# Will this change to a Trainium2 kernel pass its check?

The kernel runs 3 model parts in a row (vith, stable3, phimoe) on the 8 cores of one Trainium2 chip. It is written with Tile and Bass and kept as a source tree under src/, which a build step joins into one file. The check builds it, runs it in the instruction-level simulator with the race detector on, and compares the outputs with a reference. The source before the change passes.

## The change

~~~diff
--- a/src/common/sections.py
+++ b/src/common/sections.py
@@ -1,10 +1,13 @@
 TILES = {
-    "first": (
+    "vith": (
         "eye low lowT one_row sel cols colf eps st mv rcp upper one_all zero b_qkv row_qkv bcol_a hT xn w_raw w_qkv xs qk v "
         "qkT P w_o w_up w_down own b_o b_down xo got mix mT h2 h2T x1 all2 h2r hid0 hid1 part0 part1 part2 inbox y0 n1 nT row3 "
         "bcol rows4 angles raw3 w3 tmp3 alln hn w_o3 gates gates_f chosen chosen_b count route pick pick_g back gates_all "
-        "chosen_all w_gate0 w_gate1 w_gate1b w_upm cs sn P3a0 P3a1 P3b0 P3b1 part3 qkT3 qk3 v3 mix3 inbox3 mT3 rot turn "
-        "w_dn_b backs "
+        "chosen_all w_gate0 w_gate1 w_gate1b w_upm cs sn qk3 v3 mix3 "
+    ).split(),
+    "first": (
+        "eye low lowT sel eps st mv rcp x1 inbox y0 n1 nT row3 rows4 w3 alln hn w_o3 back cs sn P3a0 P3a1 P3b0 P3b1 part3 "
+        "qkT3 qk3 v3 mix3 inbox3 mT3 rot turn w_dn_b backs "
     ).split(),
     "second": (
         "eye low lowT sel colf eps st mv rcp y0 row3 rows4 w3 hn w_o3 pick w_gate0 w_gate1 w_gate1b w_upm cs sn P3a0 P3a1 "
@@ -14,9 +17,9 @@
 }
 def tiles(k, name):
     return [getattr(k.t, n)[:] for n in TILES[name]] + [p[:] for p in k.pa + k.pd]
-def marked(k, name):
-    k.pe.sem_inc(k.s.mark, 1)
-    return {(k.s.mark, 1): tiles(k, name)}
+def marked(k, name, mark):
+    k.pe.sem_inc(mark, 1)
+    return {(mark, 1): tiles(k, name)}
 def finished(k, name, a, d):
     return {use: tiles(k, name) for use in ((k.s.a_full, a), (k.s.a_free, a), (k.s.d_full, d), (k.s.d_free, d))}
 
--- a/src/common/sems.py
+++ b/src/common/sems.py
@@ -1,7 +1,7 @@
 NAMES = (
     "a_full", "a_free",
     "d_full", "d_free",
-    "mark",
+    "mark_v", "mark_f",
     "cst", "cst_d",
     "colf", "wsc", "wsv",
     "n_st", "n_ag", "n_sd", "n_rs", "n_xn",
@@ -14,7 +14,7 @@
     "r_mix", "r_h20", "r_h21", "r_h22",
     "r_in0", "r_in1", "r_in2", "r_in3", "r_m",
     "r_n1", "r_n2", "r_h", "r_b", "r_res",
-    "r_y00", "r_y01", "r_y10", "r_y11", "r_y20", "r_y21",
+    "r_y00", "r_y01", "r_y02", "r_y10", "r_y11", "r_y20", "r_y21",
     "t_mix", "t_h2", "t_n", "t_h", "t_y", "t_cr",
     "t_p0", "t_p1", "t_p2", "t_q0", "t_q1", "t_m",
     "cr0", "cr2", "hello",
--- a/src/schedule.py
+++ b/src/schedule.py
@@ -8,31 +8,37 @@
 def settle(k):
     s, pool = k.s, k.pool
     vith_sends = (s.t_mix, 2), (s.t_h2, 3), (s.t_n, 2), (s.t_p0, 2), (s.t_p1, 2), (s.t_p2, 2)
-    other_sends = (s.t_q0, 4), (s.t_q1, 4), (s.t_h, 1), (s.t_m, 1), (s.t_y, 8), (s.t_cr, 3), (s.hello, 1)
+    other_sends = (s.t_q0, 4), (s.t_q1, 4), (s.t_h, 1), (s.t_m, 1), (s.t_y, 9), (s.t_cr, 3), (s.hello, 1)
     for sem, n in vith_sends + other_sends:
         pool.wait_ge(sem, SENT * n)
 def store(k, out, src):
     k.nc.sync.dma_start(out=out, in_=src, cond=k.pid == 0)
 def store_rows(k, out, rows, c):
     store(k, *(x.rearrange("(a b c) n -> b a (c n)", b=16, c=c) for x in (out, rows[:, :])))
+def store_group(k, y0, u):
+    store_rows(k, k.outs[0][256 * u : 256 * u + 256, :], y0[u], 4)
+    k.tc.no_sync_barrier()
 def run(k):
     tc, nc, s, outs = k.tc, k.nc, k.s, k.outs
-    y0 = nc.dram_tensor("y0_all", [768, 1280], BF, addr_space="Shared")
+    y0 = [nc.dram_tensor(f"y0_{u}", [256, 1280], BF, addr_space="Shared") for u in range(3)]
     y1 = [nc.dram_tensor(f"y1_{g}", [256, 2560], BF, addr_space="Shared") for g in range(2)]
     y2 = [nc.dram_tensor(f"y2_{i}", [128, 2048], BF, addr_space="Shared") for i in range(2)]
-    done = {(s.r_y00, PAIR_GAIN): [y0[:, :]], (s.r_y01, PAIR_GAIN): [y0[:, :]]}
-    with tc.tile_critical(name="first", done=done):
+    done = {(s.r_y01, PAIR_GAIN): [y0[1][:, :]]}
+    with tc.tile_critical(name="vith", done=done):
         a, d = vith.front(k)
         a, d = vith.attention(k, a, d)
         a, d = vith.owner(k, a, d)
-        a, d = vith.mlp_groups(k, a, d)
+        a, d = vith.mlp_groups(k, a, d, y0[1])
+        done |= marked(k, "vith", s.mark_v)
+    store_group(k, y0, 1)
+    done = {(s.r_y00, PAIR_GAIN): [y0[0][:, :]], (s.r_y02, PAIR_GAIN): [y0[2][:, :]]}
+    with tc.tile_critical(name="first", done=done):
         a, d = stable3.first(k, a, d, y0)
-        done |= marked(k, "first")
-    store_rows(k, outs[0], y0, 4)
-    tc.no_sync_barrier()
+        done |= marked(k, "first", s.mark_f)
+    for u in (2, 0):
+        store_group(k, y0, u)
     done = {(s.r_y10, PAIR_GAIN): [y1[0][:, :]], (s.r_y11, PAIR_GAIN): [y1[1][:, :]]}
     done |= {(s.r_y20, PAIR_GAIN): [y2[0][:, :]], (s.r_y21, PAIR_GAIN): [y2[1][:, :]]}
-    done |= {(s.t_y, 8 * SENT): [y1[1][:, :]]}
     with tc.tile_critical(name="second", done=done):
         a, d = stable3.second(k, a, d, y1[0])
         k.sp.wait_ge(s.t_q1, 4 * SENT)
--- a/src/stable3/order.py
+++ b/src/stable3/order.py
@@ -81,9 +81,8 @@
         return a, vith_order.fold(k, 2, d)
     a, d = pair(k, 0, a, d, v=second_rows, values=second_columns, last=third_rows)
     phimoe_load.late_b(k, d)
-    k.pool.wait_ge(k.s.d_free, d)
-    for u, n in ((1, 2), (0, 1)):
-        vith_finish.send_rows(k, y0, u, n)
+    for u in (2, 0):
+        vith_finish.send_rows(k, y0[u], u, d)
     route.send(k)
     return a, d
 def second(k, a, d, y1):
--- a/src/vith/finish.py
+++ b/src/vith/finish.py
@@ -15,10 +15,10 @@
     k.pool.wait_ge(k.s.d_free, after_d)
     if g == 0:
         credit(k, k.s.cr0)
-def send_rows(k, y0, u, groups):
-    dst = y0[256 * u : 256 * (u + groups), :].rearrange("(i r p) n -> i r p n", r=8, p=16)
-    src = k.t.y0[32 * u : 32 * (u + groups), :]
-    push(k, dst, src, (k.s.r_y00, k.s.r_y01)[u > 0], k.s.t_y, repeat="R (i p) n -> S i R p n", sizes={"i": 2 * groups})
+def send_rows(k, y0, u, after_d):
+    k.pool.wait_ge(k.s.d_free, after_d)
+    dst = y0[:, :].rearrange("(i r p) n -> i r p n", r=8, p=16)
+    push(k, dst, k.t.y0[32 * u : 32 * u + 32, :], (k.s.r_y00, k.s.r_y01, k.s.r_y02)[u], k.s.t_y, repeat="R (i p) n -> S i R p n", sizes={"i": 2})
 def norm_group(k, n, g, after_d):
     u = GROUPS[g]
     rows = slice(32 * u, 32 * u + 32)
--- a/src/vith/order.py
+++ b/src/vith/order.py
@@ -151,7 +151,7 @@
     d = finish.fold_group(k, g, d)
     finish.give_credit(k, g, d)
     return d
-def mlp_groups(k, a, d):
+def mlp_groups(k, a, d, y0):
     for f in range(HID):
         a = mlp.up(k, 0, GROUPS[0], f, a, d)
     weights.combine(k, 6)
@@ -177,6 +177,7 @@
             d = finish.flip_group(k, 7, 0, d)
             for i, *held in sends:
                 mlp.send(k, 1, i, *held)
+            finish.send_rows(k, y0, 1, d)
             route.choose(k, d)
         if f == 2:
             d = route.places(k, d)
~~~

## Review

The diff moves the send of y0[1] into mlp_groups and splits the critical section "first" into "vith" and "first". This look opens src/vith/order.py around that hunk. Which folds, flips and waits stand around the place where the early send_rows is inserted, and what is d there?

~~~text
$ cat -n src/vith/order.py | sed -n '125,200p'
125	    a, d = out_proj.flip_mix(k, a, d)
126	    warm.keep_d(k, d, k.t.qkT[:, 0, :512], 2)
127	    after = a, d
128	    for j in range(1, 4):
129	        weights.combine(k, j)
130	    for cols in (slice(0, 640), slice(640, 960), slice(960, 1280)):
131	        d = out_proj.project(k, cols, d, *after)
132	        last = norm2.part(k, 6, cols, d)
133	    phimoe_load.first(k, d)
134	    norm2.rows(k, 6, last)
135	    norm2.send_first(k, 6)
136	    a = weights.bias(k, a)
137	    a, d = norm2.columns(k, 6, a, d)
138	    norm2.send(k, a, d)
139	    norm2.add_bias(k, 6)
140	    some = k.t.raw3[:, 0, 0].rearrange("p j c -> p (j c)")[:, :512]
141	    warm.keep_d(k, d, some, 12)
142	    warm.table(k, FN.Gelu_apprx_tanh)
143	    for j in range(4, 6):
144	        weights.combine(k, j)
145	    a, d = norm2.first_columns(k, a, d)
146	    k.pe.wait_ge(k.s.a_free, a - 1)
147	    for _ in range(3):
148	        k.pe.matmul(k.pa[a % 2][:, 0, :], k.t.eye[:], some, start=True, stop=True)
149	    return a, d
150	def fold(k, g, d):
151	    d = finish.fold_group(k, g, d)
152	    finish.give_credit(k, g, d)
153	    return d
154	def mlp_groups(k, a, d):
155	    for f in range(HID):
156	        a = mlp.up(k, 0, GROUPS[0], f, a, d)
157	    weights.combine(k, 6)
158	    phimoe_load.middle(k, a)
159	    held = a
160	    for i in range(2):
161	        a, d = mlp.down(k, 0, i, a, d, held)
162	        mlp.send(k, 0, i, a, d)
163	    for f in range(HID):
164	        a = mlp.up(k, 1, GROUPS[1], f, a, d)
165	        if f % 2 == 0:
166	            weights.combine(k, 7 + f // 2)
167	    held = a
168	    sends = []
169	    for i in range(2):
170	        a, d = mlp.down(k, 1, i, a, d, held, None if i else lambda d: fold(k, 0, d))
171	        if i == 0:
172	            finish.norm_group(k, 7, 0, d)
173	        sends.append((i, a, d))
174	    for f in range(HID):
175	        a = mlp.up(k, 2, GROUPS[2], f, a, d)
176	        if f == 0:
177	            d = finish.flip_group(k, 7, 0, d)
178	            for i, *held in sends:
179	                mlp.send(k, 1, i, *held)
180	            route.choose(k, d)
181	        if f == 2:
182	            d = route.places(k, d)
183	    stable3_load.late(k, a)
184	    phimoe_load.middle_b(k)
185	    qkv3.order_tokens(k, 0)
186	    qkv3.prepare(k, a)
187	    d = route.first_pass(k, d)
188	    held = a
189	    for i in range(2):
190	        a, d = mlp.down(k, 2, i, a, d, held)
191	        mlp.send(k, 2, i, a, d)
192	    return a, d
~~~

The early send sits at f == 0 of the third up loop, after norm_group(k, 7, 0, d) and flip_group, with d as flip_group returns it. This look, from the send_rows hunk, opens src/vith/finish.py. Which tile rows does norm_group write, on which engine, and does the d_free wait on the Pool queue cover that write?

~~~text
$ cat -n src/vith/finish.py | sed -n '1,60p'
1	from src.common import norm
2	from src.common.exchange import GAIN, credit, push
3	from src.common.flip import blocks, flip
4	from src.common.fold import fold
5	from src.vith.config import GROUPS
6	def fold_group(k, g, d):
7	    s, T = k.s, k.t
8	    u = GROUPS[g]
9	    rows = slice(32 * u, 32 * u + 32)
10	    k.pe.wait_ge(s.cst_d, 2)
11	    k.dve.wait_ge(s.xo, 2)
12	    add, out = (lambda c, x=x: x[rows, 320 * c : 320 * c + 320] for x in (T.x1, T.y0))
13	    return fold(k, d, T.inbox[:, 1 - g % 2], 0, 320, (s.r_in0, s.r_in1)[g % 2], 2 * GAIN * (g // 2 + 1), add, out)
14	def give_credit(k, g, after_d):
15	    k.pool.wait_ge(k.s.d_free, after_d)
16	    if g == 0:
17	        credit(k, k.s.cr0)
18	def send_rows(k, y0, u, groups):
19	    dst = y0[256 * u : 256 * (u + groups), :].rearrange("(i r p) n -> i r p n", r=8, p=16)
20	    src = k.t.y0[32 * u : 32 * (u + groups), :]
21	    push(k, dst, src, (k.s.r_y00, k.s.r_y01)[u > 0], k.s.t_y, repeat="R (i p) n -> S i R p n", sizes={"i": 2 * groups})
22	def norm_group(k, n, g, after_d):
23	    u = GROUPS[g]
24	    rows = slice(32 * u, 32 * u + 32)
25	    k.dve.wait_ge(k.s.d_free, after_d)
26	    x, out = k.t.y0[rows, :], k.t.n1[rows, :]
27	    norm.root(k, n, rows, norm.part(k, n, x, rows, 1280, range(4)))
28	    norm.center(k, n, x, rows, out)
29	def flip_group(k, n, g, d):
30	    s, T, u = k.s, k.t, GROUPS[g]
31	    rows = slice(32 * u, 32 * u + 32)
32	    out = blocks(k.pd[d % 2], 10, 32)
33	    k.pe.wait_ge(s.n_xn, n + 1)
34	    k.pe.wait_ge(s.d_free, max(d - 1, 0))
35	    flip(k, out, T.n1[:], rows, range(10), 10).then_inc(s.d_full, 1)
36	    k.dve.wait_ge(s.d_full, d + 1)
37	    k.dve.tensor_copy(T.nT[:, g], out).then_inc(s.d_free, 1)
38	    k.pool.wait_ge(s.d_free, d + 1)
39	    push(k, T.alln[:, g], T.nT[:, g], (s.r_n1, s.r_n2)[g], s.t_n, repeat="R p j n -> S p R j n")
40	    return d + 1
~~~

norm_group reads y0 rows and writes n1, not y0; the wait on d_free in its body is on DVE. y0 is written through fold, given T.y0 as out at lines 12 and 13. This look follows the import at line 4. Which engine writes out in fold, and does each d_free increment come after that write?

~~~text
$ cat -n src/common/fold.py | sed -n '1,40p'
1	from src.common.types import OP
2	def chunk(c):
3	    return slice(32 * c, 32 * c + 32)
4	def sums(k, slot, inbox, lo, width, last=True):
5	    for i in range(2):
6	        for c in range(4):
7	            cols = slice(lo + c * width, lo + c * width + width)
8	            op = k.pe.matmul(slot[chunk(c), 0, :width], k.t.sel[:, i, :], inbox[:, i, cols], start=i == 0, stop=i == 1 and last)
9	    return op
10	def fold(k, d, inbox, lo, width, recv, arrivals, add, out):
11	    s, pe, dve, slot = k.s, k.pe, k.dve, k.pd[d % 2]
12	    pe.wait_ge(recv, arrivals)
13	    pe.wait_ge(s.d_free, max(d - 1, 0))
14	    sums(k, slot, inbox, lo, width).then_inc(s.d_full, 1)
15	    dve.wait_ge(s.d_full, d + 1)
16	    for c in range(4):
17	        op = dve.tensor_tensor(out(c), slot[chunk(c), 0, :width], add(c), OP.add)
18	    op.then_inc(s.d_free, 1)
19	    return d + 1
~~~

This look, from the diff hunk of src/stable3/order.py, opens the file around the changed sends. When are fold for groups 1 and 2 made, and what d reaches the sends for u 2 and 0?

~~~text
$ cat -n src/stable3/order.py | sed -n '30,109p'
30	    rows = a
31	    a = qkv.project(k, "v", t, a)
32	    qkv.rotate(k, t, rows)
33	    d = also("v", a, d)[1]
34	    qkv.project(k, "qk", u, a + 1, range(5))
35	    cols = qkv.columns(k, t, a)
36	    if t == 0:
37	        warm.table(k, FN.Exp)
38	    a = rows = qkv.project(k, "qk", u, a + 1, range(5, 10))
39	    a, d = also("qk", a, d)
40	    d = scored = scores(k, t, a, d, cols)
41	    a, d = also("scores", a, d)
42	    qkv.project(k, "v", u, a, range(6))
43	    qkv.rotate(k, u, rows)
44	    d = lifted = attend.lift_tile(k, t, d, scored)
45	    a = qkv.project(k, "v", u, a, range(6, 10))
46	    if t == 2:
47	        phimoe_load.late(k, a)
48	    a = weighed = weights(k, t, a, lifted)
49	    a = cols = qkv.columns(k, u, a)
50	    a, d = also("weights", a, d)
51	    d = mixed = attend.values(k, t, d, weighed)
52	    a, d = also("values", a, d)
53	    d = attend.row_max(k, u, 0, d, cols)
54	    a = flipped = out_proj.flip_mix(k, t, a, mixed)
55	    d = scored = attend.row_max(k, u, 1, d, cols)
56	    a, d = also("mix", a, d)
57	    a, d = chunk(k, t, 0, a, d, flipped)
58	    d = lifted = attend.lift_tile(k, u, d, scored)
59	    if t == 0:
60	        k.act.wait_ge(k.s.t_p0, 2 * SENT)
61	    a, d = chunk(k, t, 1, a, d, flipped)
62	    a = weighed = weights(k, u, a, lifted)
63	    a, d = chunk(k, t, 2, a, d, flipped)
64	    d = mixed = attend.values(k, u, d, weighed)
65	    a, d = chunk(k, t, 3, a, d, flipped)
66	    a = flipped = out_proj.flip_mix(k, u, a, mixed)
67	    a, d = also("last", a, d)
68	    for c in range(4):
69	        a, d = chunk(k, u, c, a, d, flipped)
70	        if t == 0 and c == 0:
71	            qkv.order_tokens(k, 1)
72	    return a, d
73	def first(k, a, d, y0):
74	    def second_rows(a, d):
75	        d = vith_order.fold(k, 1, d)
76	        vith_finish.norm_group(k, 8, 1, d)
77	        return a, d
78	    def second_columns(a, d):
79	        return a, vith_finish.flip_group(k, 8, 1, d)
80	    def third_rows(a, d):
81	        return a, vith_order.fold(k, 2, d)
82	    a, d = pair(k, 0, a, d, v=second_rows, values=second_columns, last=third_rows)
83	    phimoe_load.late_b(k, d)
84	    k.pool.wait_ge(k.s.d_free, d)
85	    for u, n in ((1, 2), (0, 1)):
86	        vith_finish.send_rows(k, y0, u, n)
87	    route.send(k)
88	    return a, d
89	def second(k, a, d, y1):
90	    rows = []
91	    def fold(a, d):
92	        a = finish.fold_rows(k, 0, len(rows), a)
93	        rows.append(a)
94	        if len(rows) == 2:
95	            finish.give_credit(k, a)
96	            phimoe_finish.send_input(k, a)
97	        return a, d
98	    def norm(a, d):
99	        phimoe_norm.root(k, 9, rows)
100	        return a, d
101	    def send(a, d):
102	        phimoe_norm.send(k, 9)
103	        return a, d
104	    a, d = pair(k, 2, a, d, qk=fold, scores=fold, weights=norm, values=send)
105	    finish.send_first(k, y1, rows[1])
106	    return a, d
~~~

fold writes its output rows on DVE and raises d_free after them, and the early send waits for a d from the flip after that fold. Open hazards: whether group 0 is row group 1, the t_y count, semaphores in total, and tiles missing from the two TILES lists. Where are GROUPS, t_y, r_y0, NAMES, TILES, marked, finished and no_sync_barrier used in src/?

~~~text
$ grep -rnE 'GROUPS =|\bt_y\b|r_y0|NAMES|TILES|marked\(|finished\(|no_sync_barrier|PAIR_GAIN|\.mark\b|^def push|SENT =|GAIN =|tile_release|tile_critical' src
src/stable3/finish.py:23:    push(k, dst, k.t.y1[32:64, :], k.s.r_y10, k.s.t_y, repeat="R (i p) n -> S i R p n", sizes={"i": 2})
src/stable3/finish.py:27:    push(k, dst, k.t.y1b[64:96, :], k.s.r_y11, k.s.t_y, repeat="R (i p) n -> S i R p n", sizes={"i": 2})
src/schedule.py:1:from src.common.exchange import PAIR_GAIN, SENT
src/schedule.py:11:    other_sends = (s.t_q0, 4), (s.t_q1, 4), (s.t_h, 1), (s.t_m, 1), (s.t_y, 8), (s.t_cr, 3), (s.hello, 1)
src/schedule.py:23:    done = {(s.r_y00, PAIR_GAIN): [y0[:, :]], (s.r_y01, PAIR_GAIN): [y0[:, :]]}
src/schedule.py:24:    with tc.tile_critical(name="first", done=done):
src/schedule.py:30:        done |= marked(k, "first")
src/schedule.py:32:    tc.no_sync_barrier()
src/schedule.py:33:    done = {(s.r_y10, PAIR_GAIN): [y1[0][:, :]], (s.r_y11, PAIR_GAIN): [y1[1][:, :]]}
src/schedule.py:34:    done |= {(s.r_y20, PAIR_GAIN): [y2[0][:, :]], (s.r_y21, PAIR_GAIN): [y2[1][:, :]]}
src/schedule.py:35:    done |= {(s.t_y, 8 * SENT): [y1[1][:, :]]}
src/schedule.py:36:    with tc.tile_critical(name="second", done=done):
src/schedule.py:42:        done |= finished(k, "second", a, d)
src/common/sections.py:1:TILES = {
src/common/sections.py:16:    return [getattr(k.t, n)[:] for n in TILES[name]] + [p[:] for p in k.pa + k.pd]
src/common/sections.py:17:def marked(k, name):
src/common/sections.py:18:    k.pe.sem_inc(k.s.mark, 1)
src/common/sections.py:19:    return {(k.s.mark, 1): tiles(k, name)}
src/common/sections.py:20:def finished(k, name, a, d):
src/common/exchange.py:2:GAIN = 16
src/common/exchange.py:3:PAIR_GAIN = 32
src/common/exchange.py:4:SENT = 16
src/common/exchange.py:7:def push(k, dst, src, recv, sent, **pattern):
src/common/sems.py:1:NAMES = (
src/common/sems.py:17:    "r_y00", "r_y01", "r_y10", "r_y11", "r_y20", "r_y21",
src/common/sems.py:18:    "t_mix", "t_h2", "t_n", "t_h", "t_y", "t_cr",
src/common/kernel.py:4:from src.common.sems import NAMES
src/common/kernel.py:9:    k.s = SimpleNamespace(**{n: tc.alloc_semaphore(n) for n in NAMES})
src/vith/config.py:1:KT, TILES = 10, 6
src/vith/config.py:3:GROUPS = (1, 2, 0)
src/vith/order.py:10:from src.vith.config import GROUPS, HID, TILES
src/vith/finish.py:21:    push(k, dst, src, (k.s.r_y00, k.s.r_y01)[u > 0], k.s.t_y, repeat="R (i p) n -> S i R p n", sizes={"i": 2 * groups})
src/phimoe/route.py:53:    push(k, k.t.backs[:], k.t.back[:], k.s.r_b, k.s.t_y, repeat="R p n -> S p R n")
src/phimoe/finish.py:6:    push(k, k.t.res[:], k.t.y1[ROWS, :2048], k.s.r_res, k.s.t_y, rearrange="R (i p) (S n) -> S (R p) i n", sizes={"i": 2, "S": 8})
src/phimoe/finish.py:28:    push(k, dst, k.t.y2[:, i], (k.s.r_y20, k.s.r_y21)[i], k.s.t_y, repeat="R p n -> S p R n")
~~~

GROUPS is (1, 2, 0), so group 0 is rows 32 to 63 and the early send takes rows already folded. t_y has pushes at stable3 finish 23 and 27, route 53, phimoe finish 6 and 28, and send_rows. How does push in src/common/exchange.py raise the receive semaphore, and does 32 hold for a transfer of i equal to 2?

~~~text
$ cat -n src/common/exchange.py | sed -n '1,40p'
1	from src.common.types import ALL
2	GAIN = 16
3	PAIR_GAIN = 32
4	SENT = 16
5	def hello(k):
6	    k.pool.remote_sem_update_broadcast(k.s.hello, k.s.t_cr, bir_kernel_barrier=ALL)
7	def push(k, dst, src, recv, sent, **pattern):
8	    k.pool.remote_dma_broadcast_einops(dst, src, recv, sent, **pattern)
9	def scatter_tile(k, inbox, part, recv, sent):
10	    push(k, inbox, part, recv, sent, rearrange="R (S p) n -> S (R p) n")
11	def credit(k, sem):
12	    k.pool.remote_sem_update_broadcast(sem, k.s.t_cr)
~~~

This look, from the schedule.py hunk, opens the rest of the driver. What stands between the critical sections, and what still waits on t_y after the removed entry?

~~~text
$ cat -n src/schedule.py | sed -n '1,70p'
1	from src.common.exchange import PAIR_GAIN, SENT
2	from src.common.sections import finished, marked
3	from src.common.types import BF
4	from src.phimoe import further
5	from src.phimoe import order as phimoe
6	from src.stable3 import order as stable3
7	from src.vith import order as vith
8	def settle(k):
9	    s, pool = k.s, k.pool
10	    vith_sends = (s.t_mix, 2), (s.t_h2, 3), (s.t_n, 2), (s.t_p0, 2), (s.t_p1, 2), (s.t_p2, 2)
11	    other_sends = (s.t_q0, 4), (s.t_q1, 4), (s.t_h, 1), (s.t_m, 1), (s.t_y, 8), (s.t_cr, 3), (s.hello, 1)
12	    for sem, n in vith_sends + other_sends:
13	        pool.wait_ge(sem, SENT * n)
14	def store(k, out, src):
15	    k.nc.sync.dma_start(out=out, in_=src, cond=k.pid == 0)
16	def store_rows(k, out, rows, c):
17	    store(k, *(x.rearrange("(a b c) n -> b a (c n)", b=16, c=c) for x in (out, rows[:, :])))
18	def run(k):
19	    tc, nc, s, outs = k.tc, k.nc, k.s, k.outs
20	    y0 = nc.dram_tensor("y0_all", [768, 1280], BF, addr_space="Shared")
21	    y1 = [nc.dram_tensor(f"y1_{g}", [256, 2560], BF, addr_space="Shared") for g in range(2)]
22	    y2 = [nc.dram_tensor(f"y2_{i}", [128, 2048], BF, addr_space="Shared") for i in range(2)]
23	    done = {(s.r_y00, PAIR_GAIN): [y0[:, :]], (s.r_y01, PAIR_GAIN): [y0[:, :]]}
24	    with tc.tile_critical(name="first", done=done):
25	        a, d = vith.front(k)
26	        a, d = vith.attention(k, a, d)
27	        a, d = vith.owner(k, a, d)
28	        a, d = vith.mlp_groups(k, a, d)
29	        a, d = stable3.first(k, a, d, y0)
30	        done |= marked(k, "first")
31	    store_rows(k, outs[0], y0, 4)
32	    tc.no_sync_barrier()
33	    done = {(s.r_y10, PAIR_GAIN): [y1[0][:, :]], (s.r_y11, PAIR_GAIN): [y1[1][:, :]]}
34	    done |= {(s.r_y20, PAIR_GAIN): [y2[0][:, :]], (s.r_y21, PAIR_GAIN): [y2[1][:, :]]}
35	    done |= {(s.t_y, 8 * SENT): [y1[1][:, :]]}
36	    with tc.tile_critical(name="second", done=done):
37	        a, d = stable3.second(k, a, d, y1[0])
38	        k.sp.wait_ge(s.t_q1, 4 * SENT)
39	        a, d = phimoe.first_pass(k, a, d, y1[1])
40	        a, d = phimoe.output(k, a, d, y2)
41	        settle(k)
42	        done |= finished(k, "second", a, d)
43	    for g in range(2):
44	        store_rows(k, outs[1][256 * g : 256 * g + 256, :], y1[g], 2)
45	    for i in range(2):
46	        store_rows(k, outs[2][128 * i : 128 * i + 128, :], y2[i], 2)
47	    (count,) = nc.values_load_multi_w_load_instructions(
48	        k.t.count[0:1, 0:1], min_val=0, max_val=256, skip_runtime_bounds_check_because="a count of 256 tokens", bass_reorder=False
49	    )[1]
50	    further.passes(k, count, y2, outs[2])
51	    k.close.close()
~~~

The tile lists of the sections go into done, and the semaphore list grew by two names. Where in the library are tile_critical, no_sync_barrier and alloc_semaphore defined?

~~~text
$ grep -rnE 'def tile_critical|def no_sync_barrier|def alloc_semaphore|critical.*done|done.*critical|max_sem|NUM_SEM|num_sem' lib/concourse
(library or docs, not printed)
~~~

The grep pointed to tile_rust.pyi lines 673, 824 and 849. t_y has eight pushes in the old code and nine now, matching settle. The body of push does not show how much it raises recv. What does tile_critical at line 849 say of done?

~~~text
$ cat -n lib/concourse/tile_rust.pyi | sed -n '824,903p'
(library or docs, not printed)
~~~

Those lines give the signature of tile_critical and say that strict_bb_all_engine_barrier orders nothing inside its body; they do not state the meaning of done. What do the pages in docs/ say of done, and of tiles that a section touches but done leaves out?

~~~text
$ grep -rnE 'tile_critical|done=|`done`|no_sync_barrier|critical section|critical body' docs
(library or docs, not printed)
~~~

The grep pointed, among other places, to 02-tile.md lines 118 to 179: values in done count from the entry, and left-out tensors have their own rule. What do these rules say of done and of left-out tensors?

~~~text
$ cat -n docs/trainium-docs/programming-models/02-tile.md | sed -n '116,184p'
(library or docs, not printed)
~~~

Tiles moved to the list vith now end at mark_v, which PE raises after mlp_groups, where mark came only after stable3.first. Loads on SP are one place where this could matter. Which SP instructions and waits does src/ hold?

~~~text
$ grep -rnE 'k\.sp\.|sp\.(dma|wait)|nc\.sync|\bt_p[0-2]\b.*wait|wait_ge\(.*\b(t_[a-z0-9]+)\b|^def passes|tc\.(If|For)|barrier|handshake' src
src/stable3/order.py:60:        k.act.wait_ge(k.s.t_p0, 2 * SENT)
src/stable3/load.py:16:    k.sp.wait_ge(k.s.a_full, after_a)
src/schedule.py:15:    k.nc.sync.dma_start(out=out, in_=src, cond=k.pid == 0)
src/schedule.py:32:    tc.no_sync_barrier()
src/schedule.py:38:        k.sp.wait_ge(s.t_q1, 4 * SENT)
src/common/exchange.py:6:    k.pool.remote_sem_update_broadcast(k.s.hello, k.s.t_cr, bir_kernel_barrier=ALL)
src/common/kernel.py:8:    k.pe, k.act, k.dve, k.pool, k.sp = nc.tensor, nc.scalar, nc.vector, nc.gpsimd, nc.sync
src/vith/load.py:35:    k.pid = k.sp.partition_id()
src/vith/load.py:48:    k.sp.wait_ge(k.s.t_mix, 2 * SENT)
src/phimoe/further.py:33:    nc.sync.dma_start(out=part.rearrange("(i p) n -> p i n", i=2), in_=T.part4[:])
src/phimoe/further.py:37:        nc.sync.dma_start(out=T.part4[:, i], in_=total[rows, :])
src/phimoe/further.py:38:        nc.sync.dma_start(out=T.extra[:], in_=y2[i][:, :])
src/phimoe/further.py:40:        nc.sync.dma_start(out=out[rows, :], in_=T.extra[:], cond=k.pid == 0)
src/phimoe/further.py:41:def passes(k, count, y2, out, n=1):
src/phimoe/further.py:42:    with k.tc.If(count > n * SLOTS, preferred_fallthrough_block=False):
src/phimoe/load.py:19:    k.sp.wait_ge(k.s.d_full, after_d)
src/phimoe/load.py:22:            k.sp.wait_ge(k.s.r_h22, GAIN)
src/phimoe/load.py:25:    k.sp.wait_ge(k.s.a_free, after_a)
src/phimoe/load.py:26:    k.sp.wait_ge(k.s.cb_d, 10)
src/phimoe/load.py:27:    k.sp.wait_ge(k.s.r_in0, 2 * GAIN)
src/phimoe/load.py:34:    k.sp.wait_ge(k.s.r_n1, GAIN)
src/phimoe/load.py:41:        k.sp.wait_ge(sem, 2 * SENT)
src/phimoe/load.py:42:    k.sp.wait_ge(k.s.d_full, after_d)
src/phimoe/load.py:47:    k.sp.wait_ge(k.s.a_full, after_a)
src/phimoe/load.py:48:    k.sp.wait_ge(k.s.n_xn, 10)
~~~

The grep showed SP waits on semaphores at phimoe/load.py 19 to 48, stable3/load.py 16 and schedule.py 38, and SP DMAs in further.py 33 to 40; it did not show which tiles they guard or which exchanges further makes. Still open: left-out tiles, the earlier end at mark_v, and the dropped t_y entry. Does the changed kernel pass the check?

## Verdict

1. The change splits one section in two, sends y0 group 1 early, and gives each group its own DRAM tensor and receive semaphore.
2. Source rows: GROUPS is (1, 2, 0), so fold 0 (order.py 170) writes rows 32 to 63. fold.py 16 to 18 raises d_free after the writes, and the new send waits for the later d from flip_group. norm_group only reads y0 rows. Sends of 2 and 0 still wait for d after third_rows.
3. Counts: t_y has six pushes outside send_rows (stable3/finish.py 23 and 27, route.py 53, phimoe/finish.py 6, and line 28 for two y2 parts, the pair taken from its index i) plus three, which gives the settle count if each runs once. PAIR_GAIN for a push with i equal to 2 is already used for y1. push does not show the gain; likely equal.
4. Order: the increment of mark_v stands on the PE queue ahead of the section first. The SP store waits for r_y01, whose sends need nothing from the later section. A deadlock is unlikely.
5. Weighs most and open: tiles moved to the vith list end at mark_v instead of the end of first. SP loads have own waits (phimoe/load.py 19 to 48), likely enough.
6. Open: the dropped t_y entry covered y1[1]; settle still waits. Likely harmless.

Forecast: passes.

## The check

~~~text
tile_stack_vith_stable3_phimoe.py: 45 modules, 1792 lines
Relative error of output 0 in the simulator: 3.503e-03
Relative error of output 1 in the simulator: 5.013e-03
Relative error of output 2 in the simulator: 6.032e-03
1 passed
~~~

## What the pass rests on

The check passed, with relative errors of 3.503e-03, 5.013e-03 and 6.032e-03. The early send reads y0 rows 32 to 63, which fold 0 writes in mlp.down(k, 1, 0). Where does src/ place the tile y0, and what writes it?

~~~text
$ grep -rnE '\by0\b' src
src/stable3/order.py:73:def first(k, a, d, y0):
src/stable3/order.py:85:        vith_finish.send_rows(k, y0[u], u, d)
src/stable3/finish.py:9:        op = pe.matmul(slot[chunk(c), 0, :320], T.eye[:96, rows], T.y0[:, 320 * c : 320 * c + 320], start=False, stop=True)
src/schedule.py:18:def store_group(k, y0, u):
src/schedule.py:19:    store_rows(k, k.outs[0][256 * u : 256 * u + 256, :], y0[u], 4)
src/schedule.py:23:    y0 = [nc.dram_tensor(f"y0_{u}", [256, 1280], BF, addr_space="Shared") for u in range(3)]
src/schedule.py:26:    done = {(s.r_y01, PAIR_GAIN): [y0[1][:, :]]}
src/schedule.py:31:        a, d = vith.mlp_groups(k, a, d, y0[1])
src/schedule.py:33:    store_group(k, y0, 1)
src/schedule.py:34:    done = {(s.r_y00, PAIR_GAIN): [y0[0][:, :]], (s.r_y02, PAIR_GAIN): [y0[2][:, :]]}
src/schedule.py:36:        a, d = stable3.first(k, a, d, y0)
src/schedule.py:39:        store_group(k, y0, u)
src/common/sections.py:4:        "qkT P w_o w_up w_down own b_o b_down xo got mix mT h2 h2T x1 all2 h2r hid0 hid1 part0 part1 part2 inbox y0 n1 nT row3 "
src/common/sections.py:9:        "eye low lowT sel eps st mv rcp x1 inbox y0 n1 nT row3 rows4 w3 alln hn w_o3 back cs sn P3a0 P3a1 P3b0 P3b1 part3 "
src/common/sections.py:13:        "eye low lowT sel colf eps st mv rcp y0 row3 rows4 w3 hn w_o3 pick w_gate0 w_gate1 w_gate1b w_upm cs sn P3a0 P3a1 "
src/vith/order.py:154:def mlp_groups(k, a, d, y0):
src/vith/order.py:180:            finish.send_rows(k, y0, 1, d)
src/vith/plan.py:36:    "y0": (183936, (96, 1280), BF, 4, 8),
src/vith/finish.py:12:    add, out = (lambda c, x=x: x[rows, 320 * c : 320 * c + 320] for x in (T.x1, T.y0))
src/vith/finish.py:18:def send_rows(k, y0, u, after_d):
src/vith/finish.py:20:    dst = y0[:, :].rearrange("(i r p) n -> i r p n", r=8, p=16)
src/vith/finish.py:21:    push(k, dst, k.t.y0[32 * u : 32 * u + 32, :], (k.s.r_y00, k.s.r_y01, k.s.r_y02)[u], k.s.t_y, repeat="R (i p) n -> S i R p n", sizes={"i": 2})
src/vith/finish.py:26:    x, out = k.t.y0[rows, :], k.t.n1[rows, :]
~~~

vith/plan.py 36 places y0 at offset 183936 with 96 rows by 1280 in BF, and the writer is fold through finish.py 12. Which other entries of the plans in src/ lie at offsets near 183936, and with what phases?

~~~text
$ grep -rnE '\((17|18)[0-9]{4}, \(' src
src/stable3/plan.py:17:    "P3b1": (186496, (128, 2, 512), BF, 6, 7),
src/stable3/plan.py:22:    "y1": (178816, (96, 2560), BF, 7, 9),
src/stable3/plan.py:26:    "mT3": (175616, (128, 2, 3, 128), BF, 5, 7),
src/vith/plan.py:23:    "mix": (170496, (128, 6, 160), BF, 1, 2),
src/vith/plan.py:24:    "mT": (172416, (128, 10, 96), BF, 2, 2),
src/vith/plan.py:25:    "h2": (174336, (96, 1280), BF, 2, 2),
src/vith/plan.py:26:    "h2T": (176896, (128, 3, 10, 2, 16), BF, 2, 4),
src/vith/plan.py:27:    "x1": (178816, (96, 1280), F32, 2, 6),
src/vith/plan.py:29:    "h2r": (183936, (128, 2, 1280), BF, 2, 3),
src/vith/plan.py:36:    "y0": (183936, (96, 1280), BF, 4, 8),
src/vith/plan.py:37:    "n1": (186496, (96, 1280), BF, 4, 5),
src/vith/plan.py:38:    "nT": (189056, (128, 2, 10, 32), BF, 3, 6),
~~~

The second grep showed h2r at the same offset 183936 in phases 2 to 3, then y0 from phase 4. The patch only moves the early send of group 1 ahead of mlp.down(k, 1, 0), with the d of that point, so its wait no longer covers fold 0. Does the run then fail on a read of bytes that h2r wrote last?

The early send is safe because it stands behind fold 0 in order and waits for a d_free count above the DVE writes at src/common/fold.py 16 to 18. With the send ahead of mlp.down(k, 1, 0), its wait uses the older d. The Pool queue then likely starts the send of rows 32 to 63 of y0 before DVE writes them. The bytes at 183936 still hold h2r, so the simulator should report a bad read of memory that is another tensor's, not a wrong value.

~~~diff
--- a/src/vith/order.py
+++ b/src/vith/order.py
@@ -166,6 +166,7 @@
             weights.combine(k, 7 + f // 2)
     held = a
     sends = []
+    finish.send_rows(k, y0, 1, d)
     for i in range(2):
         a, d = mlp.down(k, 1, i, a, d, held, None if i else lambda d: fold(k, 0, d))
         if i == 0:
@@ -177,7 +178,6 @@
             d = finish.flip_group(k, 7, 0, d)
             for i, *held in sends:
                 mlp.send(k, 1, i, *held)
-            finish.send_rows(k, y0, 1, d)
             route.choose(k, d)
         if f == 2:
             d = route.places(k, d)
~~~

Bad read: the build should pass, and the simulator should stop at the send_rows push, whose read of y0 is likely reported as potentially conflicting with h2r or as uninitialized.

~~~text
tile_stack_vith_stable3_phimoe.py: 45 modules, 1792 lines
E   concourse.bass_interp.WorkerFailure: Worker process crashed during simulation: 1 (exit code 1), 2 (exit code 1), 3 (exit code 1), 4 (exit code 1), 5 (exit code 1), 6 (exit code 1), 7 (exit code 1), 8 (exit code 1)
E   Worker 1 raised RuntimeError: Attempt to read data for sbuf tensor timed_kernel/y0_142 (id: 55) accessed memory that's potentially conflicting with
E     - timed_kernel/h2r_135 (debug: Some(OpDebugInfo(OpDebugInfoData { op_name: None, tensorizer_id: None, filename: Some("tile_stack_vith_stable3_phimoe.py"), lineno: Some(236), bass_funcname: Some("common_arena__place"), kernel_name: Some("test_tile_stack_vith_stable3_phimoe:timed_kernel"), 
E    [len(self.mem_ids) = 115]
E   caused by RuntimeError: in instruction I-1756: OpDebugInfo(OpDebugInfoData { op_name: None, tensorizer_id: None, filename: Some("tile_stack_vith_stable3_phimoe.py"), lineno: Some(261), bass_funcname: Some("common_exchange__push"), kernel_name: Some("test_tile_stack_vith_stable3_phimoe:timed_kernel"), 
E   (The other workers' errors are in this exception's `raised`, and on stderr.)
1 failed
~~~

## Why

In src/vith/order.py the changed kernel sends y0 rows 32 to 63 after fold 0 and flip_group. The Pool queue waits for the d_free count that flip_group returned, in flip_group and again in send_rows. fold raises d_free after its DVE writes, so that count lies behind them. With the send moved ahead of mlp.down(k, 1, 0) and given the older d, the build passed and the run stopped in push, where a read of y0 met bytes of h2r, placed at the same offset 183936. That patch moved position and count together, so the run does not isolate either; no run isolates the r_y01 entry, the split tile lists or the dropped t_y entry. In these runs, the send of y0 rows held behind the fold that writes them and failed ahead of it.

Read before the verdict: src/vith/order.py:125-200, src/vith/finish.py:1-60, src/common/fold.py:1-40, src/stable3/order.py:30-109, src/common/exchange.py:1-40, src/schedule.py:1-70, lib/concourse/tile_rust.pyi:824-903, docs/trainium-docs/programming-models/02-tile.md:116-184.
